# Will this change to a Trainium2 kernel pass its check?

The kernel runs 3 model parts in a row (beit, qwen317, starcoder3) on the 8 cores of one Trainium2 chip. It is written with Tile and Bass and kept as a source tree under src/, which a build step joins into one file. The check builds it, runs it in the instruction-level simulator with the race detector on, and compares the outputs with a reference. The source before the change passes.

## The change

~~~diff
--- a/src/beit/attn.py
+++ b/src/beit/attn.py
@@ -9,7 +9,7 @@
     return (s["a_pa"], (u + 1) // 4) if u % 4 == 3 else (s["a_pd"], u + 1 - (u + 1) // 4)
 def pe(k):
     nc, s, p, pT, v = k.nc.tensor, k.sem, k.sb("b_p"), k.sb("b_pT"), k.sb("b_v")
-    clock.spin(k, 3, 6)
+    clock.spin(k, 3, 3)
     nc.wait_ge(s["l_z"], 2)
     nc.wait_ge(s["l_qe"], 3 * TILES)
     nc.wait_ge(s["l_ve"], TILES)
--- a/src/beit/ln1.py
+++ b/src/beit/ln1.py
@@ -1,13 +1,13 @@
 from src.beit import fold, load
 from src.beit.config import FT, TILES
-from src.common import clock, consts, stream
+from src.common import clock, stream
 from src.common.counts import ROOT_LN1, STAT_LN1
 from src.common.kit import ACT, ADD, MUL, SUB
 SEMS = ("l_z", "l_st", "l_hn", "l_tr", "l_ev", "l_qk", "l_v", "l_qe", "l_ve")
 def dve(k):
     nc, s = k.nc.vector, k.sem
     x, bn, mv = k.sb("b_x"), k.sb("b_bn"), k.sb("b_mv")
-    for i in range(TILES + 4):
+    for i in range(TILES + 3):
         if i < TILES:
             stream.landed(k, nc, load.X[i])
             for c in range(2):
@@ -19,15 +19,12 @@
             normalize(k, 0)
         if 2 <= i <= TILES:
             normalize(k, i - 1)
+        if i == 2:
+            fold.bias_dve(k)
         if i == 3:
-            fold.bias_dve(k)
-        if i == 4:
             fold.value_dve(k)
-        if i == TILES + 3:
-            consts.vecs_dve(k, 1)
-            consts.vecs_dve(k, 2)
-        if i >= 4:
-            n = i - 4
+        if i >= 3:
+            n = i - 3
             nc.wait_ge(s["l_v"], n + 1)
             if n == 0:
                 nc.wait_ge(s["w_d"], 5)
@@ -48,12 +45,12 @@
         if i < TILES:
             nc.wait_ge(s["stat"], STAT_LN1 + i + 1)
             nc.activation(k.sb("b_rs")[:, i : i + 1], k.sb("b_mv")[:, i, 1:2], ACT.Sqrt, bias=k.sb("eps6")[:]).then_inc(s["root"], 1)
+        if i != 1 and i <= TILES:
+            n = max(i - 1, 0)
+            nc.wait_ge(s["l_tr"], n + 1)
+            nc.activation(hT[:, :, n * 128 : (n + 1) * 128], k.bank_bf(n % 2).rearrange("p (j t) -> p j t", j=FT), ACT.Copy).then_inc(s["l_ev"], 1)
         if i == 0:
             fold.scale_act(k)
-        if 2 <= i <= TILES + 1:
-            n = i - 2
-            nc.wait_ge(s["l_tr"], n + 1)
-            nc.activation(hT[:, :, n * 128 : (n + 1) * 128], k.bank_bf(n % 2).rearrange("p (j t) -> p j t", j=FT), ACT.Copy).then_inc(s["l_ev"], 1)
         if i >= 3:
             n = i - 3
             ps, at = k.bank(4 + n % 2), slice(n * 128, (n + 1) * 128)
@@ -77,13 +74,8 @@
         if i == 0:
             fold.bias_pe(k)
             clock.spin(k, 2, 4)
-        if i == 3:
+        if i == 2:
             fold.value_pe(k)
-        if i == TILES:
-            nc.wait_ge(s["w_d"], 5)
-            consts.pe(k, 1)
-            consts.pe(k, 2)
-            clock.spin(k, 3, 4)
         if i >= 1:
             n = i - 1
             if n == 0:
--- a/src/beit/load.py
+++ b/src/beit/load.py
@@ -2,15 +2,20 @@
 from src.beit.config import ORDER, SLOT, TILES
 from src.common.consts import VECS, column
 from src.common.kit import ADD, MUL
-WQKV, BV, SMALL, TOEP, WO, WUP, WDOWN, END = 1, 8, 9, 16, 17, 19, 20, 21
-X = (0, 4, 5, 6, 7)
+WQKV, BV, TOEP, WO, WUP, SMALL, WDOWN, END = 2, 8, 9, 10, 12, 13, 20, 21
+X = (0, 1, 5, 6, 7)
 SEMS = ("b_pre", "b_ga")
 def first_loads(k):
     x, wq = k.ins["beit_x"], k.sb("b_wqkv")
     tiles = [(k.sb("b_x")[:, i, :], x[i * 128 : (i + 1) * 128, :], None) for i in range(TILES)]
     weights = [(wq[:, n, :, :], by_eight(k.ins[f"beit_w_{name}"][:, :]), None) for n, name in enumerate(("q", "k", "v"))]
-    out = tiles[:1] + weights + tiles[1:]
+    out = tiles[:2] + weights + tiles[2:]
     out.append((k.sb("b_bv")[:], k.ins["beit_b_v"][:].partition_broadcast(128), None))
+    bias = k.ins["beit_pos_bias"]
+    out.append((k.sb("b_toep")[:], bass.AP(bias[:, :].tensor, 0, [[1, 128], [1279, 2], [1, 1152]]), None))
+    wo = rows(k, "beit_w_o")
+    out += [(k.sb("b_wo")[:, j : j + 4, :], wo[:, j : j + 4, :], None) for j in (0, 4)]
+    out.append((k.sb("b_wup")[:], rows(k, "beit_w_up"), None))
     assert len(out) == SMALL
     return out
 def loads(k, pid):
@@ -19,11 +24,6 @@
     for i in ORDER:
         a = SLOT[i]
         out.append((k.sb("b_xown")[a * 16 : (a + 1) * 16, :], x[bass.ds(pid * 16 + i * 128, 16), :], None))
-    bias = k.ins["beit_pos_bias"]
-    out.append((k.sb("b_toep")[:], bass.AP(bias[:, :].tensor, 0, [[1, 128], [1279, 2], [1, 1152]]), None))
-    wo = rows(k, "beit_w_o")
-    out += [(k.sb("b_wo")[:, j : j + 4, :], wo[:, j : j + 4, :], None) for j in (0, 4)]
-    out.append((k.sb("b_wup")[:], rows(k, "beit_w_up"), None))
     out.append((k.sb("b_wdown")[:], rows(k, "beit_w_down"), (("l_qe", 3 * TILES), ("l_ve", TILES))))
     assert len(out) == END - SMALL
     return out
--- a/src/common/counts.py
+++ b/src/common/counts.py
@@ -1,4 +1,4 @@
-SEMS = ("root", "flip", "stat", "sent", "first_sent", "end1", "end2", "end3", "end4", "end5")
+SEMS = ("root", "flip", "stat", "sent", "first_sent", "end2", "end3", "end4", "end5")
 ROOT_LN1, ROOT_LN2, ROOT_QIN, ROOT_QK, ROOT_QMLP, ROOT_STAR = 0, 5, 6, 8, 10, 12
 STAT_LN1, STAT_LN2, STAT_QMLP, STAT_STAR = 0, 5, 6, 8
 
--- a/src/main.py
+++ b/src/main.py
@@ -48,21 +48,20 @@
         k.y0_all = nc.dram_tensor("y0_all", [640, 1024], BF)
         k.y1_all = nc.dram_tensor("y1_all", [256, 2048], BF)
         k.sem = sems.take(tc, LOCAL, REMOTE)
-        used = [n for n in plan.tensors if n not in (*second.FIRST_USED, *third.FIRST_USED, *fourth.FIRST_USED)]
-        end1, end2, end3, end4, end5 = (k.sem[f"end{n}"] for n in (1, 2, 3, 4, 5))
-        with tc.tile_critical(name="attention", done={(end1, 1): k.memory(used)}):
+        used = [n for n in plan.tensors if n not in (*third.FIRST_USED, *fourth.FIRST_USED)]
+        end2, end3, end4, end5 = (k.sem[f"end{n}"] for n in (2, 3, 4, 5))
+        with tc.tile_critical(name="layers", done={(end2, 1): k.memory(used), (end2, 2): [k.y0_all[:, :], k.y1_all[:, :]]}):
             first.sp(k)
+            second.sp(k)
             first.pe(k)
+            second.pe(k)
             first.act(k)
+            second.act(k)
             first.dve(k)
+            second.dve(k)
             first.pool(k)
+            second.pool(k)
         rank = nc.partition_id([mybir.EngineType.SP, mybir.EngineType.Activation])
-        with tc.tile_critical(name="hidden", done={(end2, 1): k.memory(second.USED), (end2, 2): [k.y0_all[:, :], k.y1_all[:, :]]}):
-            second.sp(k)
-            second.pe(k)
-            second.act(k)
-            second.dve(k)
-            second.pool(k)
         with tc.If(rank == 0):
             nc.sync.dma_start(out=outs[0][:, :], in_=k.y0_all[:, :], max_dma_last_dim=1024)
             nc.sync.dma_start(out=outs[1][:, :], in_=k.y1_all[:, :], max_dma_last_dim=1024)
--- a/src/qwen/load.py
+++ b/src/qwen/load.py
@@ -1,23 +1,23 @@
 from src.beit.load import END as BEIT_END, rows
 from src.common.kit import MUL
 WQ = BEIT_END
-WGU = WQ + 1
+WKV = WQ + 1
+WGU = WKV + 2
 WO = WGU + 4
-WKV = WO + 1
-WGU2 = WKV + 2
+WGU2 = WO + 1
 WDOWN = WGU2 + 2
 END = WDOWN + 6
 GATE_UP = (WGU, WGU + 1, WGU + 2, WGU + 3, WGU2, WGU2 + 1)
-SEMS = ("q_small_in",)
+SEMS = ("q_small_in", "q_gain")
 def loads(k):
     mixed, normed, handed, joined = (("a_in", 80),), (("h_in1", 16),), (("y_in1", 16), ("ss_in1", 16)), (("h2_in0", 16),)
     def projection(name, lo, n, credits):
         return k.sb("q_wqkv")[:, :, lo : lo + n], rows(k, f"qwen317_w_{name}"), credits
     def gate_up(c, n, credits):
         return k.sb("q_wgu")[:, c, :, n * 256 : (n + 1) * 256], rows(k, f"qwen317_w_{('gate', 'up')[n]}")[:, :, c * 256 : (c + 1) * 256], credits
-    out = [projection("q", 0, 256, None), gate_up(0, 0, None), gate_up(0, 1, None), gate_up(1, 0, mixed), gate_up(1, 1, mixed),
-           (k.sb("q_wo")[:], rows(k, "qwen317_w_o"), normed), projection("k", 256, 128, normed), projection("v", 384, 128, normed),
-           gate_up(2, 0, handed), gate_up(2, 1, handed)]
+    out = [projection("q", 0, 256, None), projection("k", 256, 128, None), projection("v", 384, 128, None), gate_up(0, 0, None),
+           gate_up(0, 1, mixed), gate_up(1, 0, mixed), gate_up(1, 1, mixed), (k.sb("q_wo")[:], rows(k, "qwen317_w_o"), mixed),
+           gate_up(2, 0, normed), gate_up(2, 1, normed)]
     down = rows(k, "qwen317_w_down")
     out += [(k.sb("q_wdown")[:, m, :], down[:, m, :], handed if m < 3 else joined) for m in range(6)]
     assert len(out) == END - WQ
@@ -27,11 +27,17 @@
     for n, name in enumerate(("cos", "sin")):
         k.nc.sync.dma_start(out=k.sb("q_cs")[:, :, n, :], in_=k.ins[f"qwen317_{name}"][:, :].rearrange("(a p) c -> p a c", p=128)).then_inc(s, 16)
     for n, name in enumerate(("qn", "kn")):
-        k.nc.sync.dma_start(out=k.sb("q_gn")[:, n, :], in_=k.ins[f"qwen317_g_{name}"][:].partition_broadcast(128)).then_inc(s, 16)
+        k.nc.sync.dma_start(out=k.sb("q_gnrow")[0:1, n * 128 : (n + 1) * 128], in_=k.ins[f"qwen317_g_{name}"][:].unsqueeze(0)).then_inc(s, 16)
+def gains_pe(k):
+    k.nc.tensor.wait_ge(k.sem["q_small_in"], 64)
+    k.nc.tensor.matmul(k.bank(6)[:, 0:256], k.sb("ones")[0:1, :], k.sb("q_gnrow")[0:1, :], start=True, stop=True).then_inc(k.sem["q_gain"], 1)
+def gains_dve(k):
+    k.nc.vector.wait_ge(k.sem["q_gain"], 1)
+    k.nc.vector.tensor_copy(k.sb("q_gn")[:].rearrange("p n c -> p (n c)"), k.bank(6)[:, 0:256]).then_inc(k.sem["q_gain"], 1)
 def tables_pool(k):
     nc, cs, gn, tab = k.nc.gpsimd, k.sb("q_cs"), k.sb("q_gn"), k.sb("q_tab")
     nc.wait_ge(k.sem["o_d"], 13)
-    nc.wait_ge(k.sem["q_small_in"], 64)
+    nc.wait_ge(k.sem["q_gain"], 2)
     for t in range(4):
         half = slice(0, 64) if t in (0, 3) else slice(64, 128)
         for n, heads in enumerate((slice(0, 2), slice(2, 3))):
--- a/src/qwen/mlp.py
+++ b/src/qwen/mlp.py
@@ -12,6 +12,8 @@
     if a == 0:
         stream.landed(k, nc, load.GATE_UP[2 * c])
         stream.landed(k, nc, load.GATE_UP[2 * c + 1])
+    if u == 0:
+        nc.wait_ge(s["t_a"], 9)
     if u >= 2:
         nc.wait_ge(s["m_h"], u - 1)
     for j in range(FT):
--- a/src/qwen/plan.py
+++ b/src/qwen/plan.py
@@ -13,6 +13,7 @@
     assert end <= ACTS + 40_960
     attn3, end = stack(ACTS + 45_568, ("b_hg", (128, 2, 256), BF), ("q_mixT", (128, 2, 2, 128), BF))
     attn4, end = stack(ACTS + 49_152, ("q_tab", (128, 2, 4, 3, 64), F32))
+    gains, _ = stack(ACTS + 56_064, ("q_gnrow", (1, 256), BF))
     recv, end = stack(W1 + 35_328, ("q_recv_o", (128, 2, 2048), BF))
     assert end == W2
     recv2, _ = stack(W2, ("q_recv", (128, 2, 2048), BF))
@@ -25,5 +26,5 @@
                       *mlp.ROWS, ("r_sq", (128, 2, 256), F32), ("r_g", (128, 2, 384), F32), ("r_tok", (128, 2, 64), F32), ("r_rs", (128, 2, 16), F32),
                       ("s_mom", (128, 2, 48), F32), ("s_h", (128, 2, 384), BF))
     assert end <= ACTS + 58_880, end - ACTS
-    return weights + early + attn + attn2 + attn3 + attn4 + recv + recv2 + wide + turned + inputs + tok + part + acts
+    return weights + early + attn + attn2 + attn3 + attn4 + gains + recv + recv2 + wide + turned + inputs + tok + part + acts
 
--- a/src/sections/first.py
+++ b/src/sections/first.py
@@ -17,6 +17,9 @@
     clock.spin(k, 2, 3)
     b_ln1.pe(k)
     b_attn.pe(k)
+    consts.pe(k, 1)
+    consts.pe(k, 2)
+    q_load.gains_pe(k)
     b_oproj.pe(k)
     b_mlp.up_pe(k)
     for a in range(5):
@@ -77,9 +80,12 @@
     consts.dve(k)
     b_ln1.zeros_dve(k)
     b_ln1.dve(k)
+    b_attn.dve(k)
+    consts.vecs_dve(k, 1)
+    consts.vecs_dve(k, 2)
     consts.dve_late(k)
     b_load.small_dve(k)
-    b_attn.dve(k)
+    q_load.gains_dve(k)
     b_oproj.dve(k)
     for a in range(5):
         b_mlp.down_dve(k, a)
@@ -111,8 +117,8 @@
 def pool(k):
     consts.pool(k)
     b_fold.scale_pool(k)
+    b_attn.pool(k)
     b_oproj.residual_pool(k)
-    b_attn.pool(k)
     b_oproj.pool(k)
     q_load.tables_pool(k)
     for a in range(5):
@@ -130,10 +136,7 @@
     stream.issue(k, b_load.first_loads(k), 0)
     consts.loads(k, k.nc.sync, 1)
     consts.loads(k, k.nc.sync, 2)
+    q_load.small_sp(k)
     stream.issue(k, b_load.loads(k, k.nc.sync.partition_id()), b_load.SMALL)
-    q_load.small_sp(k)
     stream.issue(k, q_load.loads(k), b_load.END, b_load.END)
-    for name, count in (("x_o", 8), ("t_a", 9), ("x_d", 3), ("x_ed", 4), ("x_ea", 4), ("h2_in0", 16)):
-        k.nc.sync.wait_ge(k.sem[name], count)
-    k.nc.sync.nop().then_inc(k.sem["end1"], 1)
 
--- a/src/sections/second.py
+++ b/src/sections/second.py
@@ -6,9 +6,6 @@
 from src.star import mlp as s_mlp
 from src.star import norm as s_norm
 Q, S = q_mlp.M, s_mlp.M
-FIRST_USED = ("q_hx0", "q_hx1", "m_tok", "s_hx0", "s_hx1", "s_bup", "q_recv", "q_y1T", "q_y1", "m_hid", "m_silu", "s_mom", "s_t", "s_h", "s_h_all", "s_wup", "s_wdown", "s_bd", "s_res", "s_part", "s_recv", "s_xa", "s_xb", "s_xr")
-USED = (*FIRST_USED, "b_y0", "ident", "pick", "ones", "ones32", "twos32", "eps5", "eps6", "warm", "vecs2", "b_y0T", "q_recv_o", "q_h2T", "q_h2_all", "q_wgu", "q_wdown", "q_part", "q_x1T",
-        "r_sq", "r_g", "r_tok", "r_rs")
 def pe(k):
     q_mlp.up_pe(k, 0, lambda: q_oproj.sum_pe(k, 1))
     q_oproj.square_pe(k, 1)
~~~

## Review

The diff moves calls in pe, dve, pool and sp of src/sections/first.py and drops the end1 waits. Question: in what order do PE and ACT run their calls there?

~~~text
$ cat -n src/sections/first.py | sed -n '1,80p'
1	from src.beit import attn as b_attn
2	from src.beit import fold as b_fold
3	from src.beit import ln1 as b_ln1
4	from src.beit import load as b_load
5	from src.beit import mlp as b_mlp
6	from src.beit import oproj as b_oproj
7	from src.beit import tail as b_tail
8	from src.common import clock, consts, stream
9	from src.qwen import attn as q_attn
10	from src.qwen import load as q_load
11	from src.qwen import oproj as q_oproj
12	from src.qwen import qkv as q_qkv
13	def pe(k):
14	    k.nc.tensor.wait_ge(k.sem["c_pool"], 4)
15	    clock.spin(k, 3, 6)
16	    consts.pe(k, 0)
17	    clock.spin(k, 2, 3)
18	    b_ln1.pe(k)
19	    b_attn.pe(k)
20	    b_oproj.pe(k)
21	    b_mlp.up_pe(k)
22	    for a in range(5):
23	        b_mlp.down_pe(k, a)
24	        if a in (2, 3):
25	            b_tail.reduce_pe(k, a - 2)
26	        if a in (3, 4):
27	            b_tail.square_pe(k, a - 3)
28	    q_qkv.pe(k, 0, 0, 16)
29	    for a in (2, 3, 4):
30	        b_tail.reduce_pe(k, a)
31	    q_qkv.pe(k, 1, 0, 8)
32	    q_attn.turn_pe(k, 0)
33	    q_qkv.pe(k, 1, 8, 12)
34	    q_attn.scores_pe(k, 0)
35	    q_qkv.pe(k, 1, 12, 16)
36	    q_attn.weights_pe(k, 0)
37	    q_attn.mix_pe(k, 0)
38	    q_oproj.pe(k, 0, 0, 2)
39	    q_attn.turn_pe(k, 1)
40	    q_oproj.pe(k, 0, 2, 4)
41	    q_attn.scores_pe(k, 1)
42	    q_attn.weights_pe(k, 1)
43	    q_attn.mix_pe(k, 1)
44	    q_oproj.sum_pe(k, 0)
45	    q_oproj.pe(k, 1, 0, 2)
46	    q_oproj.square_pe(k, 0)
47	    q_oproj.pe(k, 1, 2, 4)
48	    for a in range(5):
49	        b_tail.rows_pe(k, a)
50	def act(k):
51	    b_load.gains(k, k.nc.scalar)
52	    consts.loads(k, k.nc.scalar, 0)
53	    b_ln1.act(k)
54	    b_attn.act(k)
55	    b_oproj.act(k)
56	    b_mlp.up_act(k)
57	    for a in range(5):
58	        b_mlp.down_act(k, a)
59	        if a in (2, 3):
60	            b_tail.square_act(k, a - 2)
61	        if a in (3, 4):
62	            b_tail.square_out(k, a - 3)
63	    k.warm("Sqrt", 5)
64	    q_qkv.root_act(k, 0)
65	    q_qkv.root_act(k, 1)
66	    q_qkv.empty_act(k, 0)
67	    q_attn.soft_act(k, 0)
68	    q_qkv.empty_act(k, 1)
69	    q_oproj.empty_act(k, 0)
70	    q_attn.soft_act(k, 1)
71	    k.warm("Sqrt", 2)
72	    q_oproj.rows_act(k, 0)
73	    q_oproj.empty_act(k, 1)
74	    for a in range(5):
75	        b_tail.rows_act(k, a)
76	def dve(k):
77	    consts.dve(k)
78	    b_ln1.zeros_dve(k)
79	    b_ln1.dve(k)
80	    consts.dve_late(k)
~~~

The result gave PE order (lines 13-49) and act order; DVE after line 80, pool and sp stay unprinted. The PE now runs consts.pe(k,1), consts.pe(k,2) and gains_pe between lines 19 and 20. From the diff: which banks do consts.pe and vecs_dve use, and which counts do they wait for or raise?

~~~text
$ cat -n src/common/consts.py | sed -n '1,80p'
1	from concourse import mybir
2	from src.common.kit import ADD, BF, F32, FREE
3	PACKS = (
4	    (("beit_b_q", 1), ("beit_b_k", 1)),
5	    (("beit_g_m", 8), ("beit_b_m", 8), ("beit_b_up", 4), ("beit_b_down", 8), ("beit_ls_m", 8)),
6	    (("qwen317_g_a", 16), ("qwen317_g_m", 16), ("starcoder3_g_m", 24), ("starcoder3_b_m", 24), ("starcoder3_b_up", 6)),
7	)
8	WIDTH = tuple(sum(n for _, n in pack) for pack in PACKS)
9	SEMS = ("c_pool", "c_d", "c_v0", "c_v1", "c_v2", "c_p")
10	VECS = (7, 8, 9)
11	PLACE = ((3, 600), (2, 0), (2, 64))
12	MASKED = -1e30
13	def rows():
14	    return [("ident", (128, 128), BF), ("flip", (128, 128), BF), ("pick", (128, 16), BF), ("spread", (128, 240), BF), ("ident32", (128, 128), F32), ("ones", (128, 128), BF),
15	            *((f"vecs{p}", (128, w), F32) for p, w in enumerate(WIDTH)),
16	            ("mask", (128, 128), BF), ("warm", (128, 8), F32), ("ones32", (128, 1), F32), ("twos32", (128, 1), F32), ("eps6", (128, 1), F32), ("eps5", (128, 1), F32)]
17	def column(k, name, j, n=1):
18	    for p, pack in enumerate(PACKS):
19	        at = 0
20	        for other, count in pack:
21	            if other == name:
22	                return k.sb(f"vecs{p}")[:, at + j : at + j + n]
23	            at += count
24	    raise KeyError(name)
25	def loads(k, engine, p):
26	    at = 0
27	    for name, n in PACKS[p]:
28	        src = k.ins[name][:].rearrange("(j f) -> j f", f=128)
29	        engine.dma_start(out=k.sb(f"vec_rows{p}")[at : at + n, :], in_=src).then_inc(k.sem[f"c_v{p}"], 16)
30	        at += n
31	def pool(k):
32	    nc, s = k.nc.gpsimd, k.sem["c_pool"]
33	    for name in ("ident", "flip", "mask"):
34	        nc.memset(k.sb(name)[:], 0.0).then_inc(s, 1)
35	    differ, least = mybir.AluOpType.not_equal, mybir.AluOpType.is_ge
36	    for n, (name, step, base, op, fill) in enumerate((("ident", -1, 0, differ, 1.0), ("flip", 1, -127, differ, 1.0), ("mask", -1, 0, least, MASKED))):
37	        t = k.sb(name)[:]
38	        nc.wait_ge(s, n + 1)
39	        nc.affine_select(out=t, in_=t, pattern=[[step, 128]], compare_op=op, fill=fill, base=base, channel_multiplier=1).then_inc(s, 1)
40	def dve(k):
41	    nc, s = k.nc.vector, k.sem
42	    for name, value in (("eps6", 1e-6), ("eps5", 1e-5), ("ones", 1.0), ("ones32", 1.0), ("twos32", 2.0), ("spread", 0.0)):
43	        nc.memset(k.sb(name)[:], value).then_inc(s["c_d"], 1)
44	def turned(k, p):
45	    return k.bank_bf(PLACE[p][0])[:, PLACE[p][1] : PLACE[p][1] + WIDTH[p]]
46	def vecs_dve(k, p):
47	    k.nc.vector.wait_ge(k.sem["c_p"], 3 if p else 1)
48	    k.nc.vector.tensor_copy(k.sb(f"vecs{p}")[:], turned(k, p)).then_inc(k.sem["c_d"], 1)
49	def dve_late(k):
50	    nc, s, ident = k.nc.vector, k.sem, k.sb("ident")
51	    nc.wait_ge(s["c_pool"], 4)
52	    nc.tensor_copy(k.sb("ident32")[:], ident[:]).then_inc(s["c_d"], 1)
53	    with k.nc.allow_low_precision("sums of zeros and one 1 are exact"):
54	        nc.tensor_reduce(k.sb("pick")[:], ident[:].rearrange("p (r q) -> p q r", q=16), axis=FREE, op=ADD).then_inc(s["c_d"], 1)
55	    nc.wait_ge(s["c_d"], 11)
56	    nc.tensor_copy(k.sb("spread")[:, 112:128], k.sb("pick")[:]).then_inc(s["c_d"], 1)
57	def pe(k, p):
58	    nc, s, n = k.nc.tensor, k.sem, WIDTH[p]
59	    nc.wait_ge(s["c_pool"], 4)
60	    nc.wait_ge(s[f"c_v{p}"], 16 * len(PACKS[p]))
61	    nc.transpose(turned(k, p), k.sb(f"vec_rows{p}")[0:n, :], k.sb("ident")[0:n, 0:n]).then_inc(s["c_p"], 1)
~~~

Both turns write bank 2 at columns 0 and 64 (PLACE, line 11), wait only for c_pool and c_v counts, and vecs_dve waits c_p 3. Nothing there waits for earlier readers of bank 2. From the diff's b_attn: which banks do its PE calls write, and which engines read them last?

~~~text
$ cat -n src/beit/attn.py | sed -n '1,80p'
1	from src.beit import load
2	from src.beit.config import ORDER, TILES
3	from src.common import clock, exchange, stream
4	from src.common.kit import ACT, FREE, MAX
5	UNITS, DEPTH = 2 * TILES, 3
6	SEMS = ("a_s", "a_max", "a_exp", "a_rec", "a_pt", "a_pd", "a_pa", "a_av", "a_mix", "a_sent")
7	REMOTE = ("a_in",)
8	def emptied(s, u):
9	    return (s["a_pa"], (u + 1) // 4) if u % 4 == 3 else (s["a_pd"], u + 1 - (u + 1) // 4)
10	def pe(k):
11	    nc, s, p, pT, v = k.nc.tensor, k.sem, k.sb("b_p"), k.sb("b_pT"), k.sb("b_v")
12	    clock.spin(k, 3, 6)
13	    nc.wait_ge(s["l_z"], 2)
14	    nc.wait_ge(s["l_qe"], 3 * TILES)
15	    nc.wait_ge(s["l_ve"], TILES)
16	    stream.landed(k, nc, load.TOEP)
17	    for u in range(DEPTH):
18	        scores(k, u)
19	    for u in range(UNITS):
20	        nc.wait_ge(s["a_exp"], u + 1)
21	        if u:
22	            nc.wait_ge(*emptied(s, u - 1))
23	        for c in range(TILES):
24	            tr = nc.transpose(k.bank_bf(6)[:, c * 128 : (c + 1) * 128], p[:, u % DEPTH, c * 128 : (c + 1) * 128], k.sb("ident")[:])
25	        tr.then_inc(s["a_pt"], 1)
26	        if u + DEPTH < UNITS:
27	            scores(k, u + DEPTH)
28	        nc.wait_ge(*emptied(s, u))
29	        if u:
30	            nc.wait_ge(s["a_mix"], u)
31	        head = u % 2 * 64
32	        for c in range(TILES):
33	            mm = nc.matmul(k.bank(7)[:, 0:64], pT[:, u % 2, c * 128 : (c + 1) * 128], v[:, c, head : head + 64], start=c == 0, stop=c == TILES - 1)
34	        mm.then_inc(s["a_av"], 1)
35	def scores(k, u):
36	    nc, i, head = k.nc.tensor, ORDER[u // 2], u % 2
37	    ps, u0 = banks(k, u), 512 - 128 * i
38	    for lo, hi in ((0, 512), (512, 640)):
39	        nc.matmul(ps[:, lo:hi], k.sb("flip")[:], k.sb("b_toep")[:, head, u0 + lo : u0 + hi], start=True, stop=False)
40	        mm = nc.matmul(ps[:, lo:hi], k.sb("b_qT")[:, head, i * 128 : (i + 1) * 128], k.sb("b_kT")[:, lo:hi], start=False, stop=True)
41	    mm.then_inc(k.sem["a_s"], 1)
42	def banks(k, u):
43	    return k.bank(2 * (u % DEPTH), 2)
44	def dve(k):
45	    nc, s = k.nc.vector, k.sem
46	    for u in range(-2, UNITS):
47	        if u + 2 < UNITS:
48	            n = u + 2
49	            nc.wait_ge(s["a_s"], n + 1)
50	            nc.tensor_reduce(k.sb("b_nmax")[:, n : n + 1], banks(k, n)[:, 0:640], axis=FREE, op=MAX, negate=True).then_inc(s["a_max"], 1)
51	        if u >= 0:
52	            nc.wait_ge(s["a_exp"], u + 1)
53	            nc.reciprocal(k.sb("b_rec")[:, u : u + 1], k.sb("b_sum")[:, u : u + 1]).then_inc(s["a_rec"], 1)
54	            if u % 4 != 3:
55	                nc.wait_ge(s["a_pt"], u + 1)
56	                if u >= 2:
57	                    nc.wait_ge(s["a_av"], u - 1)
58	                nc.tensor_copy(k.sb("b_pT")[:, u % 2, :], k.bank_bf(6)[:, 0:640]).then_inc(s["a_pd"], 1)
59	def act(k):
60	    nc, s = k.nc.scalar, k.sem
61	    for u in range(UNITS + 2):
62	        if u < UNITS:
63	            nc.wait_ge(s["a_max"], u + 1)
64	            if u >= DEPTH:
65	                nc.wait_ge(s["a_pt"], u - DEPTH + 1)
66	            nc.activation(k.sb("b_p")[:, u % DEPTH, :], banks(k, u)[:, 0:640], ACT.Exp, bias=k.sb("b_nmax")[:, u : u + 1],
67	                          accum_out=k.sb("b_sum")[:, u : u + 1]).then_inc(s["a_exp"], 1)
68	        if 1 <= u <= UNITS and u % 4 == 0:
69	            n = u - 1
70	            nc.wait_ge(s["a_pt"], n + 1)
71	            nc.wait_ge(s["a_av"], n - 1)
72	            nc.activation(k.sb("b_pT")[:, 1, :], k.bank_bf(6)[:, 0:640], ACT.Copy).then_inc(s["a_pa"], 1)
73	        if u >= 2:
74	            n = u - 2
75	            nc.wait_ge(s["a_av"], n + 1)
76	            nc.wait_ge(s["a_rec"], n + 1)
77	            nc.activation(k.sb("b_mix")[:, n // 2, n % 2 * 64 : n % 2 * 64 + 64], k.bank(7)[:, 0:64], ACT.Copy,
78	                          scale=k.sb("b_rec")[:, n : n + 1]).then_inc(s["a_mix"], 1)
79	def pool(k):
80	    for a in range(TILES):
~~~

Attention scores write banks 0 to 5 (line 43), line 24 writes bank 6, line 33 bank 7. Line 20 waits a_exp 10 and line 28 waits a_pd 8 for the last unit, before the moved turns and gains matmul. From first.py line 20, b_oproj follows: does its PE code overwrite banks 2 or 6 before DVE copies them, and what does residual_pool need?

~~~text
$ cat -n src/beit/oproj.py | sed -n '1,80p'
1	from src.beit import load
2	from src.beit.config import FT, OWN, TILES
3	from src.common import clock, exchange, stream
4	from src.common.consts import column
5	from src.common.counts import ROOT_LN2, STAT_LN2
6	from src.common.kit import ACT, ADD, MUL, SUB
7	SEMS = ("o_p", "o_d", "o_a", "o_xb", "h_sent")
8	RESIDUAL = 19
9	QUARTERS, QUARTER = 4, 256
10	REMOTE = ("h_in0", "h_in1")
11	HALF = FT // 2
12	PIECE = 4
13	def pe(k):
14	    nc, s, ident, mixo, h2 = k.nc.tensor, k.sem, k.sb("ident"), k.sb("b_mixo"), k.sb("b_h2")
15	    clock.spin(k, 5, 10)
16	    nc.wait_ge(s["a_in"], exchange.LANDED * TILES)
17	    turn(nc, (k.bank_bf(0), k.bank_bf(1)), mixo, ident, s["o_p"])
18	    nc.wait_ge(s["o_d"], 1)
19	    nc.wait_ge(s["o_a"], 1)
20	    for n in range(QUARTERS):
21	        for j in range(FT):
22	            if n == 0 and j % HALF == 0:
23	                stream.landed(k, nc, load.WO + j // HALF)
24	            mm = nc.matmul(quarter(k, n), k.sb("b_mixT")[:, j, :], k.sb("b_wo")[:, j, n * QUARTER : (n + 1) * QUARTER], start=j == 0, stop=j == FT - 1)
25	        mm.then_inc(s["o_p"], 1)
26	    turn(nc, (k.bank_bf(4), k.bank_bf(5)), h2, ident, s["o_p"], ((s["o_d"], 15), (s["o_a"], 2)))
27	    nc.wait_ge(s["o_d"], 12)
28	    for j in range(FT):
29	        t = nc.transpose(k.bank(6 + j // HALF)[:, j % HALF * OWN : (j % HALF + 1) * OWN], k.sb("b_x1")[:, j * 128 : (j + 1) * 128], k.sb("ident32")[0:OWN, 0:OWN])
30	        if j % HALF == HALF - 1:
31	            t.then_inc(s["o_p"], 1)
32	def quarter(k, n):
33	    return k.bank(n)[0:OWN, 0:QUARTER]
34	def residual_pool(k):
35	    nc, s, xb = k.nc.gpsimd, k.sem["o_xb"], k.sb("b_xb")
36	    nc.wait_ge(k.sem["l_ve"], TILES)
37	    for n in range(7):
38	        stream.landed(k, nc, load.SMALL + n)
39	    nc.tensor_tensor(xb[:], k.sb("b_bo")[:], k.sb("b_lsa")[:], MUL).then_inc(s, 1)
40	    nc.wait_ge(s, 1)
41	    nc.tensor_tensor(xb[:], xb[:], k.sb("b_xown")[:], ADD).then_inc(s, 1)
42	def turn(nc, banks, src, ident, done, ready=None):
43	    for j in range(FT):
44	        if ready and j % HALF == 0:
45	            nc.wait_ge(*ready[j // HALF])
46	        t = nc.transpose(banks[j // HALF][:, j % HALF * OWN : (j % HALF + 1) * OWN], src[:, j * 128 : (j + 1) * 128], ident[0:OWN, 0:OWN])
47	        if j % HALF == HALF - 1:
48	            t.then_inc(done, 1)
49	def dve(k):
50	    nc, s, x1, xb = k.nc.vector, k.sem, k.sb("b_x1"), k.sb("b_xb")
51	    bn, mv, rs = k.sb("b_bn")[0:OWN], k.sb("b_mv")[0:OWN], k.sb("b_rs")[0:OWN]
52	    nc.wait_ge(s["o_p"], 1)
53	    nc.tensor_copy(k.sb("b_mixT")[:, 0:HALF, :], k.bank_bf(0)[:, 0 : HALF * OWN].rearrange("p (j t) -> p j t", t=OWN)).then_inc(s["o_d"], 1)
54	    nc.wait_ge(s["o_xb"], 2)
55	    for n in range(QUARTERS):
56	        at = slice(n * QUARTER, (n + 1) * QUARTER)
57	        nc.wait_ge(s["o_p"], 3 + n)
58	        nc.tensor_tensor(x1[:, at], quarter(k, n), k.sb("b_lsa")[:, at], MUL).then_inc(s["o_d"], 1)
59	        nc.wait_ge(s["o_d"], 3 * n + 2)
60	        nc.tensor_tensor(x1[:, at], x1[:, at], xb[:, at], ADD).then_inc(s["o_d"], 1)
61	        nc.wait_ge(s["o_d"], 3 * n + 3)
62	        nc.bn_stats(out=bn[:, n // 2, n % 2, :], in_=x1[:, at]).then_inc(s["o_d"], 1)
63	    nc.wait_ge(s["o_d"], 13)
64	    nc.bn_aggr(out=mv[:, 0, :], in_=bn[:, 0:2, :, :].rearrange("p a b c -> p (a b) c")).then_inc(s["stat"], 1)
65	    nc.wait_ge(s["root"], ROOT_LN2 + 1)
66	    nc.reciprocal(rs[:, 0:1], rs[:, 0:1]).then_inc(s["flip"], 1)
67	    nc.wait_ge(s["flip"], ROOT_LN2 + 1)
68	    nc.scalar_tensor_tensor(rs[:, 1:2], mv[:, 0, 0:1], -1.0, rs[:, 0:1], MUL, MUL).then_inc(s["o_d"], 1)
69	    nc.tensor_scalar(k.sb("b_h2")[:, 0:512], x1[:, 0:512], mv[:, 0, 0:1], rs[:, 0:1], SUB, MUL).then_inc(s["o_d"], 1)
70	    nc.wait_ge(s["o_p"], 7)
71	    for j in range(HALF):
72	        nc.tensor_scalar(k.sb("b_h2T")[:, j, :], k.bank_bf(4)[:, j * OWN : (j + 1) * OWN], column(k, "beit_g_m", j), column(k, "beit_b_m", j), MUL, ADD).then_inc(s["o_d"], 1)
73	    for h in range(2):
74	        nc.wait_ge(s["o_p"], 9 + h)
75	        src = k.bank(6 + h)[:, 0 : HALF * OWN].rearrange("p (j a q) -> p a j q", j=HALF, q=16)
76	        out = k.sb("b_xbT")[:, :, h * HALF : (h + 1) * HALF, :]
77	        for a in range(TILES):
78	            bias = k.sb("b_bdl")[:, h * HALF : (h + 1) * HALF].unsqueeze(2).to_broadcast([128, HALF, 16])
79	            nc.tensor_tensor(out[:, a, :, :], src[:, a, :, :], bias, ADD).then_inc(s["o_d"], 1)
80	def act(k):
~~~

The lines closed it: PE writes bank 2 only after o_d 1 (line 18), raised on DVE at line 53 after the moved copies; residual_pool needs l_ve and loads SMALL to SMALL+6. From consts.py: who waits for c_d, c_p, o_xb, SMALL, VECS, end1, or uses q_gn, and do moved copies change a count someone relies on?

~~~text
$ grep -rnE '"c_d"|"c_p"|"end1"|o_xb|VECS|q_gn|vec_rows|\bENGINE_ONLY\b|w_d"|\.SMALL|RESIDUAL|l_z"' src
src/qwen/plan.py:8:    early, end = stack(TAIL, ("q_ss", (16, 2), F32), ("q_ss_all", (128, 2), F32), ("q_cs", (128, 2, 2, 64), BF), ("q_gn", (128, 2, 128), BF))
src/qwen/load.py:30:        k.nc.sync.dma_start(out=k.sb("q_gn")[:, n, :], in_=k.ins[f"qwen317_g_{name}"][:].partition_broadcast(128)).then_inc(s, 16)
src/qwen/load.py:32:    nc, cs, gn, tab = k.nc.gpsimd, k.sb("q_cs"), k.sb("q_gn"), k.sb("q_tab")
src/sections/first.py:133:    stream.issue(k, b_load.loads(k, k.nc.sync.partition_id()), b_load.SMALL)
src/sections/first.py:138:    k.nc.sync.nop().then_inc(k.sem["end1"], 1)
src/common/counts.py:1:SEMS = ("root", "flip", "stat", "sent", "first_sent", "end1", "end2", "end3", "end4", "end5")
src/common/consts.py:9:SEMS = ("c_pool", "c_d", "c_v0", "c_v1", "c_v2", "c_p")
src/common/consts.py:10:VECS = (7, 8, 9)
src/common/consts.py:29:        engine.dma_start(out=k.sb(f"vec_rows{p}")[at : at + n, :], in_=src).then_inc(k.sem[f"c_v{p}"], 16)
src/common/consts.py:43:        nc.memset(k.sb(name)[:], value).then_inc(s["c_d"], 1)
src/common/consts.py:47:    k.nc.vector.wait_ge(k.sem["c_p"], 3 if p else 1)
src/common/consts.py:48:    k.nc.vector.tensor_copy(k.sb(f"vecs{p}")[:], turned(k, p)).then_inc(k.sem["c_d"], 1)
src/common/consts.py:52:    nc.tensor_copy(k.sb("ident32")[:], ident[:]).then_inc(s["c_d"], 1)
src/common/consts.py:54:        nc.tensor_reduce(k.sb("pick")[:], ident[:].rearrange("p (r q) -> p q r", q=16), axis=FREE, op=ADD).then_inc(s["c_d"], 1)
src/common/consts.py:55:    nc.wait_ge(s["c_d"], 11)
src/common/consts.py:56:    nc.tensor_copy(k.sb("spread")[:, 112:128], k.sb("pick")[:]).then_inc(s["c_d"], 1)
src/common/consts.py:61:    nc.transpose(turned(k, p), k.sb(f"vec_rows{p}")[0:n, :], k.sb("ident")[0:n, 0:n]).then_inc(s["c_p"], 1)
src/beit/mlp.py:3:from src.beit.oproj import PIECE, RESIDUAL
src/beit/mlp.py:18:            nc.wait_ge(s["o_d"], RESIDUAL + 2 * TILES)
src/beit/attn.py:13:    nc.wait_ge(s["l_z"], 2)
src/beit/plan.py:10:    packs, _ = stack(ACTS + 55_296, ("vec_rows0", (128, 128), BF), ("vec_rows1", (128, 128), BF), ("vec_rows2", (128, 128), BF))
src/beit/fold.py:4:from src.common.consts import VECS, column
src/beit/fold.py:6:SEMS = ("w_pool", "w_act", "w_b", "w_d")
src/beit/fold.py:13:    nc.wait_ge(s["w_d"], 1)
src/beit/fold.py:20:    nc.wait_ge(s["w_d"], 1)
src/beit/fold.py:26:    nc.wait_ge(s["w_d"], 1)
src/beit/fold.py:37:    nc.wait_ge(s["w_d"], 4)
src/beit/fold.py:43:    nc.tensor_copy(k.sb("b_g32")[:], k.sb("b_gb")[:, 0, :]).then_inc(s["w_d"], 1)
src/beit/fold.py:48:    nc.wait_ge(s["c_d"], VECS[0])
src/beit/fold.py:49:    nc.tensor_scalar(k.sb("b_q8")[:], k.bank(3)[:, 0:1], column(k, "beit_b_q", 0), 0.125, ADD, MUL).then_inc(s["w_d"], 1)
src/beit/fold.py:50:    nc.tensor_scalar(k.sb("b_kb")[:], k.bank(3)[:, 1:2], column(k, "beit_b_k", 0), 0.0, ADD, ADD).then_inc(s["w_d"], 1)
src/beit/fold.py:51:    nc.tensor_copy(k.sb("b_vrow")[0:1, :], k.bank(3)[0:1, 128:256]).then_inc(s["w_d"], 1)
src/beit/fold.py:56:    nc.tensor_tensor(k.sb("b_bvb")[:], k.bank(2)[:, 0:128], k.sb("b_bv")[:], ADD).then_inc(s["w_d"], 1)
src/beit/load.py:3:from src.common.consts import VECS, column
src/beit/load.py:39:    nc.wait_ge(k.sem["c_d"], VECS[1])
src/beit/ln1.py:6:SEMS = ("l_z", "l_st", "l_hn", "l_tr", "l_ev", "l_qk", "l_v", "l_qe", "l_ve")
src/beit/ln1.py:33:                nc.wait_ge(s["w_d"], 5)
src/beit/ln1.py:44:        k.nc.vector.memset(k.sb("b_qT")[other, head, :], 0.0).then_inc(k.sem["l_z"], 1)
src/beit/ln1.py:62:                nc.wait_ge(s["w_d"], 3)
src/beit/ln1.py:83:            nc.wait_ge(s["w_d"], 5)
(45 lines in all)
~~~

Line 23 of oproj.py and the diff tie waits to stream positions that were renumbered. Question: how do issue and landed map a stream position to a semaphore count?

~~~text
$ cat -n src/common/stream.py | sed -n '1,60p'
1	from src.common.sems import RING
2	RUN = 512
3	def names():
4	    return [f"ring{n}" for n in range(RING)]
5	def issue(k, loads, first, first_short=1 << 30):
6	    sp = k.nc.sync
7	    for n, (out, src, credit) in enumerate(loads, first):
8	        if n >= RING:
9	            sp.wait_ge(k.sem[f"ring{n % RING}"], 16 * (n // RING))
10	        long = n >= first_short and len(src.shape) == 2 and src.shape[1] > RUN
11	        for name, count in credit or ():
12	            sp.wait_ge(k.sem[name], count)
13	        sp.dma_start(out=out, in_=src, max_dma_last_dim=RUN if long else None).then_inc(k.sem[f"ring{n % RING}"], 16)
14	def landed(k, engine, n):
15	    engine.wait_ge(k.sem[f"ring{n % RING}"], 16 * (n // RING + 1))
~~~

The printed count waits hold VECS[1] 8 and vecs0 7; the list was cut at 40 of 45. Ring waits map position to ring n mod RING. plan.py line 10 puts vec_rows at ACTS+55,296 and vec_rows1 and vec_rows2 are now read after attention. Question: which tiles in src/beit/plan.py share those bytes, or the TAIL bytes of q_cs?

~~~text
$ cat -n src/beit/plan.py | sed -n '1,60p'
1	from src.common.arena import stack
2	from src.common.kit import BF, F32
3	from src.common.layout import ACTS, TAIL, W1
4	def plan():
5	    weights, _ = stack(W1, ("b_toep", (128, 2, 1152), BF), ("b_wqkv", (128, 3, 8, 128), BF), ("b_wo", (128, 8, 1024), BF),
6	                       ("b_wup", (128, 8, 512), BF), ("b_wdown", (128, 4, 1024), BF))
7	    folded, _ = stack(W1 + 35_328, ("b_wf", (128, 3, 8, 128), BF), ("b_bvb", (128, 128), F32), ("b_vrow", (1, 128), F32), ("b_one", (1, 128), F32),
8	                      ("b_kb", (128, 1), F32))
9	    weights2, _ = stack(ACTS + 40_960, ("b_p", (128, 3, 640), BF))
10	    packs, _ = stack(ACTS + 55_296, ("vec_rows0", (128, 128), BF), ("vec_rows1", (128, 128), BF), ("vec_rows2", (128, 128), BF))
11	    first, _ = stack(ACTS, ("b_x", (128, 5, 1024), BF), ("b_hT", (128, 8, 640), BF))
12	    attn, end = stack(ACTS + 20_480, ("b_qT", (128, 2, 640), BF), ("b_kT", (128, 640), BF), ("b_v", (128, 5, 128), BF),
13	                      ("b_pT", (128, 2, 640), BF), ("b_mix", (128, 5, 128), BF), ("b_gb", (128, 2, 8), BF), ("b_g32", (128, 8), F32))
14	    assert end <= ACTS + 30_720
15	    ring, _ = stack(ACTS + 30_720, ("b_h", (128, 5, 1024), BF))
16	    mlp, _ = stack(ACTS, ("b_h2T_all", (128, 8, 8, 80), BF), ("b_recv", (128, 5, 1024), BF), ("b_part", (128, 5, 1024), BF),
17	                   ("b_hidT", (128, 4, 640), BF), ("b_h2", (80, 1024), BF), ("b_h2T", (128, 8, 80), BF))
18	    keep, end = stack(ACTS + 40_960, ("b_x1", (80, 1024), F32), ("b_xb", (80, 1024), F32), ("b_bo", (80, 1024), BF),
19	                      ("b_lsa", (80, 1024), BF), ("b_mixo", (80, 1024), BF), ("b_mixT", (128, 8, 80), BF), ("b_bv", (128, 128), BF),
20	                      ("b_xown", (80, 1024), BF), ("b_bn", (128, 5, 2, 6), F32), ("b_mv", (128, 5, 2), F32), ("b_rs", (128, 5), F32),
21	                      ("b_nmax", (128, 10), F32), ("b_sum", (128, 10), F32), ("b_rec", (128, 10), F32), ("b_q8", (128, 1), F32),
22	                      ("b_bdl", (128, 8), F32), ("b_lsmT", (128, 8), F32), ("b_xbT", (128, 5, 8, 16), F32), ("b_y0T", (128, 5, 128), BF),
23	                      ("b_ytmp", (128, 2, 8, 16), F32), ("b_ysq", (128, 2, 128), BF), ("b_y0", (128, 5, 128), BF))
24	    assert end <= TAIL, end - ACTS
25	    return weights + weights2 + packs + folded + first + attn + ring + mlp + keep
~~~

The grep showed q_gn and q_cs at TAIL from qwen/plan.py line 8, and small_sp now fills q_cs before the beit small loads. Question: which tiles lie at the bytes that q_gnrow and q_tab take?

~~~text
$ cat -n src/qwen/plan.py | sed -n '1,30p'
1	from src.common import mlp
2	from src.common.arena import stack
3	from src.common.kit import BF, F32
4	from src.common.layout import ACTS, TAIL, W1, W2
5	def plan():
6	    weights, end = stack(W2, ("q_wqkv", (128, 16, 512), BF), ("q_wo", (128, 2, 2048), BF), ("q_wgu", (128, 3, 16, 512), BF), ("q_wdown", (128, 6, 2048), BF))
7	    assert end == ACTS
8	    early, end = stack(TAIL, ("q_ss", (16, 2), F32), ("q_ss_all", (128, 2), F32), ("q_cs", (128, 2, 2, 64), BF), ("q_gn", (128, 2, 128), BF))
9	    attn, end = stack(ACTS + 20_480, ("q_un", (128, 2, 512), F32), ("q_rope", (128, 4, 3, 64), F32), ("q_qk", (128, 2, 3, 128), BF), ("q_qkT", (128, 2, 3, 128), BF))
10	    assert end == ACTS + 30_720
11	    attn2, end = stack(ACTS + 34_816, ("q_junk", (128, 3, 128), BF), ("q_v", (128, 2, 128), BF), ("q_p", (128, 2, 2, 256), BF), ("q_pT", (128, 2, 4, 128), BF),
12	                       ("q_small", (128, 64), F32))
13	    assert end <= ACTS + 40_960
14	    attn3, end = stack(ACTS + 45_568, ("b_hg", (128, 2, 256), BF), ("q_mixT", (128, 2, 2, 128), BF))
15	    attn4, end = stack(ACTS + 49_152, ("q_tab", (128, 2, 4, 3, 64), F32))
16	    recv, end = stack(W1 + 35_328, ("q_recv_o", (128, 2, 2048), BF))
17	    assert end == W2
18	    recv2, _ = stack(W2, ("q_recv", (128, 2, 2048), BF))
19	    wide, _ = stack(ACTS, ("q_h_all", (128, 2, 8, 256), BF), ("q_h2_all", (128, 2, 8, 256), BF))
20	    turned = stack(ACTS + 8_192, ("q_hT0", (128, 16, 128), BF))[0] + stack(ACTS + 30_720, ("q_hT1", (128, 16, 128), BF))[0]
21	    inputs, _ = stack(ACTS + 28_672, ("q_hx0", (128, 16, 128), BF), ("q_hx1", (128, 16, 128), BF))
22	    tok, _ = stack(TAIL + 64, ("m_tok", (128, 2, 256), BF))
23	    part, _ = stack(ACTS, ("q_part", (128, 2, 2048), BF))
24	    acts, end = stack(ACTS + 40_960, ("q_x1T", (128, 2, 256), F32), ("q_h2T", (128, 2, 256), BF), ("q_y1T", (128, 2, 384), BF), ("q_y1", (128, 2, 256), BF),
25	                      *mlp.ROWS, ("r_sq", (128, 2, 256), F32), ("r_g", (128, 2, 384), F32), ("r_tok", (128, 2, 64), F32), ("r_rs", (128, 2, 16), F32),
26	                      ("s_mom", (128, 2, 48), F32), ("s_h", (128, 2, 384), BF))
27	    assert end <= ACTS + 58_880, end - ACTS
28	    return weights + early + attn + attn2 + attn3 + attn4 + recv + recv2 + wide + turned + inputs + tok + part + acts
~~~

keep puts b_mixT at ACTS+55,296 to 56,576 (45,056+4,096+2,048×3 to 55,296), exactly over vec_rows and q_gnrow. DVE writes the first half of b_mixT after o_p 1, behind the PE readers. No tile of the beit plan lies at TAIL. The diff shifts ln1 by one pass: do the printed waits of its three engines (DVE, ACT, PE) still run forward?

~~~text
$ cat -n src/beit/ln1.py | sed -n '8,87p'
8	    nc, s = k.nc.vector, k.sem
9	    x, bn, mv = k.sb("b_x"), k.sb("b_bn"), k.sb("b_mv")
10	    for i in range(TILES + 4):
11	        if i < TILES:
12	            stream.landed(k, nc, load.X[i])
13	            for c in range(2):
14	                nc.bn_stats(out=bn[:, i, c, :], in_=x[:, i, c * 512 : (c + 1) * 512]).then_inc(s["l_st"], 1)
15	            nc.wait_ge(s["l_st"], 2 * i + 2)
16	            nc.bn_aggr(out=mv[:, i, :], in_=bn[:, i, :, :]).then_inc(s["stat"], 1)
17	        if i == 0:
18	            fold.first_dve(k)
19	            normalize(k, 0)
20	        if 2 <= i <= TILES:
21	            normalize(k, i - 1)
22	        if i == 3:
23	            fold.bias_dve(k)
24	        if i == 4:
25	            fold.value_dve(k)
26	        if i == TILES + 3:
27	            consts.vecs_dve(k, 1)
28	            consts.vecs_dve(k, 2)
29	        if i >= 4:
30	            n = i - 4
31	            nc.wait_ge(s["l_v"], n + 1)
32	            if n == 0:
33	                nc.wait_ge(s["w_d"], 5)
34	            nc.tensor_tensor(k.sb("b_v")[:, n, :], k.bank(6 + n % 2)[:, 0:128], k.sb("b_bvb")[:], ADD).then_inc(s["l_ve"], 1)
35	def normalize(k, n):
36	    nc, s, rs = k.nc.vector, k.sem, k.sb("b_rs")[:, n : n + 1]
37	    nc.wait_ge(s["root"], ROOT_LN1 + n + 1)
38	    nc.reciprocal(rs, rs).then_inc(s["flip"], 1)
39	    nc.wait_ge(s["flip"], ROOT_LN1 + n + 1)
40	    nc.tensor_scalar(k.sb("b_h")[:, n, :], k.sb("b_x")[:, n, :], k.sb("b_mv")[:, n, 0:1], rs, SUB, MUL).then_inc(s["l_hn"], 1)
41	def zeros_dve(k):
42	    for head in range(2):
43	        other = slice(64 - head * 64, 128 - head * 64)
44	        k.nc.vector.memset(k.sb("b_qT")[other, head, :], 0.0).then_inc(k.sem["l_z"], 1)
45	def act(k):
46	    nc, s, hT = k.nc.scalar, k.sem, k.sb("b_hT")
47	    for i in range(TILES + 3):
48	        if i < TILES:
49	            nc.wait_ge(s["stat"], STAT_LN1 + i + 1)
50	            nc.activation(k.sb("b_rs")[:, i : i + 1], k.sb("b_mv")[:, i, 1:2], ACT.Sqrt, bias=k.sb("eps6")[:]).then_inc(s["root"], 1)
51	        if i == 0:
52	            fold.scale_act(k)
53	        if 2 <= i <= TILES + 1:
54	            n = i - 2
55	            nc.wait_ge(s["l_tr"], n + 1)
56	            nc.activation(hT[:, :, n * 128 : (n + 1) * 128], k.bank_bf(n % 2).rearrange("p (j t) -> p j t", j=FT), ACT.Copy).then_inc(s["l_ev"], 1)
57	        if i >= 3:
58	            n = i - 3
59	            ps, at = k.bank(4 + n % 2), slice(n * 128, (n + 1) * 128)
60	            nc.wait_ge(s["l_qk"], 2 * n + 2)
61	            if n == 0:
62	                nc.wait_ge(s["w_d"], 3)
63	            for head in range(2):
64	                own = slice(head * 64, head * 64 + 64)
65	                nc.activation(k.sb("b_qT")[own, head, at], ps[own, 0:128], ACT.Identity, bias=k.sb("b_q8")[own], scale=0.125).then_inc(s["l_qe"], 1)
66	            nc.activation(k.sb("b_kT")[:, at], ps[:, 128:256], ACT.Identity, bias=k.sb("b_kb")[:]).then_inc(s["l_qe"], 1)
67	def pe(k):
68	    nc, s, h, hT, w = k.nc.tensor, k.sem, k.sb("b_h"), k.sb("b_hT"), k.sb("b_wf")
69	    for i in range(TILES + 1):
70	        if i < TILES:
71	            nc.wait_ge(s["l_hn"], i + 1)
72	            if i >= 2:
73	                nc.wait_ge(s["l_ev"], i - 1)
74	            for j in range(FT):
75	                t = nc.transpose(k.bank_bf(i % 2)[:, j * 128 : (j + 1) * 128], h[:, i, j::FT], k.sb("ident")[:])
76	            t.then_inc(s["l_tr"], 1)
77	        if i == 0:
78	            fold.bias_pe(k)
79	            clock.spin(k, 2, 4)
80	        if i == 3:
81	            fold.value_pe(k)
82	        if i == TILES:
83	            nc.wait_ge(s["w_d"], 5)
84	            consts.pe(k, 1)
85	            consts.pe(k, 2)
86	            clock.spin(k, 3, 4)
87	        if i >= 1:
~~~

All waits printed in ln1 run forward: act at i=0 needs l_tr 1, raised by PE after normalize(0); fold.first_dve and the PE lines after 87 stay open. The diff joins both critical sections and drops the end1 gate. Question: what do PE, ACT and DVE run first in src/sections/second.py?

~~~text
$ cat -n src/sections/second.py | sed -n '8,87p'
8	Q, S = q_mlp.M, s_mlp.M
9	FIRST_USED = ("q_hx0", "q_hx1", "m_tok", "s_hx0", "s_hx1", "s_bup", "q_recv", "q_y1T", "q_y1", "m_hid", "m_silu", "s_mom", "s_t", "s_h", "s_h_all", "s_wup", "s_wdown", "s_bd", "s_res", "s_part", "s_recv", "s_xa", "s_xb", "s_xr")
10	USED = (*FIRST_USED, "b_y0", "ident", "pick", "ones", "ones32", "twos32", "eps5", "eps6", "warm", "vecs2", "b_y0T", "q_recv_o", "q_h2T", "q_h2_all", "q_wgu", "q_wdown", "q_part", "q_x1T",
11	        "r_sq", "r_g", "r_tok", "r_rs")
12	def pe(k):
13	    q_mlp.up_pe(k, 0, lambda: q_oproj.sum_pe(k, 1))
14	    q_oproj.square_pe(k, 1)
15	    q_mlp.up_pe(k, 1)
16	    mlp.turn_pe(k, Q, 0)
17	    q_mlp.up_pe(k, 2)
18	    mlp.turn_pe(k, Q, 1)
19	    mlp.down_pe(k, Q, 0, lambda: mlp.turn_pe(k, Q, 2))
20	    q_mlp.up_pe(k, 3)
21	    q_mlp.up_pe(k, 4)
22	    mlp.turn_pe(k, Q, 3)
23	    s_norm.sum_pe(k, 0)
24	    q_mlp.up_pe(k, 5, lambda: s_norm.total_pe(k, 0))
25	    mlp.turn_pe(k, Q, 4)
26	    mlp.down_pe(k, Q, 1, lambda: mlp.turn_pe(k, Q, 5))
27	    s_mlp.up_pe(k, 0)
28	    s_mlp.up_pe(k, 1)
29	    s_norm.rows_pe(k, 0)
30	    mlp.turn_pe(k, S, 0)
31	    s_mlp.up_pe(k, 2, lambda: s_norm.sum_pe(k, 1))
32	    mlp.turn_pe(k, S, 1)
33	    s_norm.total_pe(k, 1)
34	    mlp.down_pe(k, S, 0, lambda: mlp.turn_pe(k, S, 2))
35	    s_norm.rows_pe(k, 1)
36	def act(k):
37	    q_oproj.rows_act(k, 1)
38	    k.warm("Silu", 3)
39	    for u in (0, 1, 2):
40	        q_mlp.up_act(k, u)
41	    mlp.down_act(k, Q, 0)
42	    q_mlp.up_act(k, 3)
43	    q_mlp.up_act(k, 4)
44	    s_norm.out_act(k, 0)
45	    s_norm.root_act(k, 0)
46	    k.warm("Silu", 6)
47	    q_mlp.up_act(k, 5)
48	    mlp.down_act(k, Q, 1)
49	    s_norm.rows_act(k, 0)
50	    k.warm("Gelu_apprx_tanh", 4)
51	    for u in (0, 1):
52	        s_mlp.up_act(k, u)
53	    s_norm.out_act(k, 1)
54	    s_mlp.up_act(k, 2)
55	    s_norm.root_act(k, 1)
56	    k.warm("Gelu_apprx_tanh", 5)
57	    mlp.down_act(k, S, 0)
58	    s_norm.rows_act(k, 1)
59	def dve(k):
60	    mlp.order_dve(k, Q, 0)
61	    q_oproj.rows_dve(k, 1)
62	    q_oproj.norm_dve(k, 1)
63	    q_mlp.up_dve(k, 0)
64	    q_mlp.up_dve(k, 1)
65	    mlp.turn_dve(k, Q, 0)
66	    q_mlp.up_dve(k, 2)
67	    mlp.turn_dve(k, Q, 1)
68	    mlp.turn_dve(k, Q, 2)
69	    mlp.down_dve(k, Q, 0)
70	    mlp.order_dve(k, Q, 1)
71	    q_mlp.up_dve(k, 3)
72	    q_mlp.up_dve(k, 4)
73	    mlp.turn_dve(k, Q, 3)
74	    s_norm.out_dve(k, 0)
75	    s_norm.moments_dve(k, 0)
76	    s_norm.norm_dve(k, 0)
77	    q_mlp.up_dve(k, 5)
78	    mlp.turn_dve(k, Q, 4)
79	    mlp.turn_dve(k, Q, 5)
80	    mlp.down_dve(k, Q, 1)
81	    mlp.order_dve(k, S, 0)
82	    s_norm.order_dve(k, 0)
83	    mlp.turn_dve(k, S, 0)
84	    s_norm.out_dve(k, 1)
85	    mlp.turn_dve(k, S, 1)
86	    s_norm.moments_dve(k, 1)
87	    mlp.turn_dve(k, S, 2)
~~~

PE runs q_mlp.up_pe(0), with q_oproj.sum_pe(1) inside, right after b_tail.rows_pe; DVE opens with mlp.order_dve; SP lines lie past line 87, so the star loads stay open. The diff adds a t_a 9 wait for u 0. Question: which banks and tiles do up_pe, up_act and up_dve touch?

~~~text
$ cat -n src/qwen/mlp.py | sed -n '1,50p'
1	from src.common import stream
2	from src.common.kit import ACT, MUL
3	from src.common.mlp import CHUNK, CHUNKS, ordered
4	from src.qwen import load
5	from src.qwen.config import FT
6	class M:
7	    arrived, gathered, input, tiles, order = "h2_in", "q_h2_all", "q_hx", FT, 0
8	    down, down_load, part, recv = "q_wdown", load.WDOWN, "q_part", "q_recv"
9	    unit, half, first, chunks, sent = 0, 0, 0, 4, 32
10	def up_pe(k, u, halfway=None):
11	    nc, s, a, c = k.nc.tensor, k.sem, u // CHUNKS, u % CHUNKS
12	    if a == 0:
13	        stream.landed(k, nc, load.GATE_UP[2 * c])
14	        stream.landed(k, nc, load.GATE_UP[2 * c + 1])
15	    if u >= 2:
16	        nc.wait_ge(s["m_h"], u - 1)
17	    for j in range(FT):
18	        ordered(k, M, a, j)
19	        if halfway and j == FT // 2:
20	            halfway()
21	        mm = nc.matmul(k.bank(u % 2), k.sb(f"q_hx{a}")[:, j, :], k.sb("q_wgu")[:, c, j, :], start=j == 0, stop=j == FT - 1)
22	    mm.then_inc(s["m_u"], 1)
23	def up_act(k, u):
24	    nc, s = k.nc.scalar, k.sem
25	    nc.wait_ge(s["m_u"], u + 1)
26	    if u >= 2:
27	        nc.wait_ge(s["m_h"], u - 1)
28	    nc.activation(k.sb("m_silu")[:, u % 2, :], k.bank(u % 2)[:, 0:CHUNK], ACT.Silu).then_inc(s["m_s"], 1)
29	def up_dve(k, u):
30	    nc, s = k.nc.vector, k.sem
31	    nc.wait_ge(s["m_s"], u + 1)
32	    if u >= 2:
33	        nc.wait_ge(s["m_t"], u - 1)
34	    nc.tensor_tensor(k.sb("m_tok")[:, u % 2, :], k.bank(u % 2)[:, CHUNK : 2 * CHUNK], k.sb("m_silu")[:, u % 2, :], MUL).then_inc(s["m_h"], 1)
~~~

up_pe writes bank u % 2, bank 0 for u 0 and bank 1 for u 1, and m_tok follows m_s. The last PE work before it is b_tail.rows_pe for a 0 to 4 (first.py line 49). Question: in which banks does rows_pe write, who empties them, and does t_a 9 cover those readers for banks 0 and 1?

~~~text
$ cat -n src/beit/tail.py | sed -n '20,99p'
20	def bank(k, a):
21	    return k.bank((0, 1, 6, 7, 5)[a])
22	def reduce_dve(k, a):
23	    nc, s, tmp = k.nc.vector, k.sem, k.sb("b_ytmp")[:, a % 2, :, :]
24	    nc.wait_ge(s["t_p"], SUM[a])
25	    if a >= 2:
26	        nc.wait_ge(s["t_d"], 2 * a - 2)
27	    scale = k.sb("b_lsmT")[:].unsqueeze(2).to_broadcast([128, FT, 16])
28	    nc.tensor_tensor(tmp, bank(k, a)[:, 0:128].rearrange("p (j q) -> p j q", q=16), scale, MUL).then_inc(s["t_d"], 1)
29	    nc.wait_ge(s["t_d"], 2 * a + 1)
30	    nc.tensor_tensor(k.sb("b_y0T")[:, a, :], tmp.rearrange("p j q -> p (j q)"), k.sb("b_xbT")[:, a, :, :].rearrange("p j q -> p (j q)"), ADD).then_inc(s["t_d"], 1)
31	def square_act(k, a):
32	    nc, s = k.nc.scalar, k.sem
33	    nc.wait_ge(s["t_d"], 2 * a + 2)
34	    nc.activation(k.sb("b_ysq")[:, a, :], k.sb("b_y0T")[:, a, :], ACT.Square).then_inc(s["t_a"], 1)
35	def square_pe(k, a):
36	    nc, s = k.nc.tensor, k.sem
37	    nc.wait_ge(s["t_a"], a + 1)
38	    nc.wait_ge(s["d_ea" if a else "d_ed"], 3)
39	    for j in range(FT):
40	        mm = nc.matmul(k.bank(4 + a)[0:16, 0:1], k.sb("b_ysq")[:, a, j * 16 : (j + 1) * 16], k.sb("ones")[:, 0:1], start=j == 0, stop=j == FT - 1)
41	    mm.then_inc(s["t_p"], 1)
42	def square_out(k, a):
43	    nc, s = k.nc.scalar, k.sem
44	    nc.wait_ge(s["t_p"], a + 3)
45	    nc.activation(k.sb("q_ss")[:, a : a + 1], k.bank(4 + a)[0:16, 0:1], ACT.Copy).then_inc(s["t_a"], 1)
46	def gain_dve(k, a):
47	    nc, s = k.nc.vector, k.sem
48	    nc.wait_ge(s["t_d"], 2 * a + 2)
49	    out = k.sb("b_hg")[:, a, :].rearrange("p (n c) -> p n c", n=2)
50	    for n in range(2):
51	        op = nc.tensor_tensor(rows.tiles(out[:, n, :]), rows.tiles(k.sb("b_y0T")[:, a, :]), rows.each_token(column(k, "qwen317_g_a", 8 * n, 8), 8), MUL)
52	    op.then_inc(s["t_g"], 1)
53	def early_pool(k, a):
54	    k.nc.gpsimd.wait_ge(k.sem["t_g"], a + 1)
55	    exchange.spread(k, k.sb("q_h_all")[:, a, :, :], k.sb("b_hg")[:, a, :], "R p t -> S p R t", f"y_in{a}", "y_sent")
56	def square_pool(k, a):
57	    k.nc.gpsimd.wait_ge(k.sem["t_a"], a + 3)
58	    exchange.spread(k, k.sb("q_ss_all")[:, a : a + 1], k.sb("q_ss")[:, a : a + 1], "R q c -> S (R q) c", f"ss_in{a}", "y_sent")
59	def rows_pe(k, a):
60	    nc, s = k.nc.tensor, k.sem
61	    nc.wait_ge(s["t_d"], 2 * a + 2)
62	    nc.wait_ge(s["q_un"], 2)
63	    if a >= 2:
64	        nc.wait_ge(s["t_a"], a + 3)
65	    nc.transpose(k.bank_bf(a % 2)[:, 0:128], k.sb("b_y0T")[:, a, :], k.sb("ident")[:]).then_inc(s["t_p"], 1)
66	def rows_act(k, a):
67	    nc, s = k.nc.scalar, k.sem
68	    nc.wait_ge(s["t_p"], a + 8)
69	    nc.activation(k.sb("b_y0")[:, a, :], k.bank_bf(a % 2)[:, 0:128], ACT.Copy).then_inc(s["t_a"], 1)
70	def rows_pool(k):
71	    def place(a):
72	        tile = k.y0_all[ORDER[a] * 128 : ORDER[a] * 128 + 128, :]
73	        return lambda rank: tile[16 * rank : 16 * rank + 16, :].rearrange("q (j f) -> j q f", j=FT)
74	    k.nc.gpsimd.wait_ge(k.sem["t_a"], 9)
75	    exchange.to_first(k, [(place(a), k.sb("b_y0")[:, a, :]) for a in range(TILES)], "y0_in")
~~~

The lines answered it: rows_pe writes bank a % 2, rows_act empties it, and t_a reaches 9 from 2 square_act, 2 square_out and 5 rows_act increments, so banks 0 and 1 are empty before u 0. Still unread: the SP loads of second.py with their credits, fold.py's bodies and ln1 after line 87.

## Verdict

1. The change moves the constant turns after attention, spreads the q/k gains by a matmul in bank 6, shortens the ln1 pipeline, reorders loads and joins two critical sections, dropping end1.
2. Banks 2 and 6: attn.py line 20 (a_exp 10) and line 28 (a_pd 8) free them before the turns and the gains matmul. oproj.py line 18 holds the writes to bank 2 until o_d 1, which DVE raises after its copies. The bank 6 transposes wait for o_d 12. Closed.
3. Memory: vec_rows and q_gnrow lie at ACTS+55,296 to 56,576, exactly under b_mixT. DVE fills its half after o_p 1, behind the PE readers; the ACT half likely waits for o_p 2 (unread). q_tab ends at ACTS+55,296 and starts after o_d 13.
4. ln1: the printed waits run forward; act at i=0 needs l_tr 1. fold.first_dve is unread, so a cycle there stays open and unlikely.
5. Joined sections: end1 kept tail rows and MLP apart. rows_pe writes banks 0 and 1; t_a totals 2+2+5=9, so the new wait in up_pe covers every rows_act read before banks 0 and 1 are rewritten. This is the heaviest risk read, and it holds.
6. Open: star loads once stood behind end1 (x_o 8 among its waits). Their credits were not read; they likely carry their own, since SP also stops at h2_in0 16. Weighed as open, the result is still likely a pass.

Forecast: passes.

## The check

~~~text
tile_stack_beit_qwen317_starcoder3.py: 37 modules, 1741 lines
Relative error of output 0 in the simulator: 3.366e-03
Relative error of output 1 in the simulator: 4.791e-03
Relative error of output 2 in the simulator: 5.373e-03
1 passed
~~~

## What the pass rests on

The check passed with relative errors 3.366e-03, 4.791e-03 and 5.373e-03, so the forecast held, though the star loads and fold.py stayed unread. With the end1 gate gone, the t_a 9 wait in up_pe stands between the tail rows and bank 0. Question: does taking it away alone make the check fail, and by which detector?

src/qwen/mlp.py up_pe waits for t_a 9 at u 0, so that rows_act has copied the transposes of rows_pe out of banks 0 and 1 before the matmuls overwrite them. The removed end1 gate did this before. Without the wait, PE passes from the transpose of a 4 in bank 0 to the first matmul into bank 0, while rows_act may still be reading there for b_y0. The printed waits of up_pe name no ACT count for those reads, so the race detector should find PE writing against an ACT read.

~~~diff
--- a/src/qwen/mlp.py
+++ b/src/qwen/mlp.py
@@ -12,8 +12,6 @@
     if a == 0:
         stream.landed(k, nc, load.GATE_UP[2 * c])
         stream.landed(k, nc, load.GATE_UP[2 * c + 1])
-    if u == 0:
-        nc.wait_ge(s["t_a"], 9)
     if u >= 2:
         nc.wait_ge(s["m_h"], u - 1)
     for j in range(FT):
~~~

Data race: the race detector likely reports the ACT read of bank 0 in b_tail.rows_act against the PE matmul of q_mlp.up_pe at u 0.

~~~text
tile_stack_beit_qwen317_starcoder3.py: 37 modules, 1739 lines
E   concourse.bass_interp.WorkerRaceCondition: Worker process crashed during simulation: 1 (exit code 1), 2 (exit code 1), 3 (exit code 1), 4 (exit code 1), 5 (exit code 1), 6 (exit code 1), 7 (exit code 1)
E   Worker 1 raised bass_rust.PsumBankConflict: PSUM bank conflict (core 0): PE WRITE(psum_all) and the earlier Activation READ(psum_all) both use PSUM bank 0, partitions 0-31, and nothing orders them: the earlier instruction is Activation instruction #110 and engine PE is only synchronized with Activation instructions through #108. Two engines may not access one 2048-byte PSUM bank within the same 32-partition quadrant at the same time, reads included and whether or not their bytes overlap (here partitions 0-127 on Activation and 0-127 on PE): the bank is one single-ported RAM per partition and the hardware does not arbitrate. On trn2 the NEFF runs to completion and NRT reports TRAINIUM_NC_ERROR_TYPE_PSUM_COLLISION (NRT_EXEC_COMPLETED_WITH_ERR, code 1004), a colliding read can return corrupted data and a colliding Activation or DVE write is mostly dropped; measured for every pairing of a PE write, an Activation read or write and a DVE read or write in one block, clean across quadrants and across banks. Order the two with a semaphore wait, or put them on different banks. (neuron-cc's
E   Prior Instruction I-2153 : ACT Activation wait:S[t_p]>=12 out=[dt.bfloat16@timed_kernel/b_y0_161_set+512:[[640, 128], [1, 128]]] in=[dt.bfloat16@psum_all_set:[[8192, 128], [1, 128]], 0, 1, 0] func=ActivationFunctionType.Copy  update:S[t_a]++1 layer=timed_kernel
E   Current Instruction I-1487 :  PE Matmult wait:S[m_o]>=1 out=[dt.float32@psum_all_set:[[4096, 128], [1, 512]]] in=[dt.bfloat16@timed_kernel/q_wgu_164_set:[[24576, 128], [1, 512]], dt.bfloat16@timed_kernel/q_hx0_189_set:[[2048, 128], [1, 128]]] start_tensor_calc=True stop_tensor_calc=False tile_size=(128, 128) tile_position=(0, 0)  layer=timed_kernel
E   Prior READ AP: PhysicalAccessPattern(ap=[[8192, 128], [1, 128]], offset=0, dtype=dt.bfloat16, dynamic_ap_info=None, memref='psum_all', memsetref='psum_all_set', shape_register=None, bass_ap=None)
E   Current WRITE AP: PhysicalAccessPattern(ap=[[4096, 128], [1, 512]], offset=0, dtype=dt.float32, dynamic_ap_info=None, memref='psum_all', memsetref='psum_all_set', shape_register=None, bass_ap=None)
E   Prior Instruction Traceback:
E     File "test_sim_stack_beit_qwen317_starcoder3.py", line 1161, in test_tile_stack_beit_qwen317_starcoder3
E       _rtest()
E     File "test_sim_stack_beit_qwen317_starcoder3.py", line 867, in test_tile_stack_beit_qwen317_starcoder3
E       _ret = tile_stack_beit_qwen317_starcoder3_kernel(tc, ins, outs)
E     File "src/main.py:58, in tile_stack_beit_qwen317_starcoder3_kernel
E       sections_first__act(k)
E     File "src/sections/first.py:78, in sections_first__act
E       beit_tail__rows_act(k, a)
E     File "src/beit/tail.py:69, in beit_tail__rows_act
E       nc.activation(k.sb("b_y0")[:, a, :], k.bank_bf(a % 2)[:, 0:128], common_kit__ACT.Copy).then_inc(s["t_a"], 1)
E   Current Instruction Traceback:
E     File "test_sim_stack_beit_qwen317_starcoder3.py", line 1161, in test_tile_stack_beit_qwen317_starcoder3
E       _rtest()
E     File "test_sim_stack_beit_qwen317_starcoder3.py", line 867, in test_tile_stack_beit_qwen317_starcoder3
E       _ret = tile_stack_beit_qwen317_starcoder3_kernel(tc, ins, outs)
E     File "src/main.py:57, in tile_stack_beit_qwen317_starcoder3_kernel
E       sections_second__pe(k)
E     File "src/sections/second.py:10, in sections_second__pe
E       qwen_mlp__up_pe(k, 0, lambda: qwen_oproj__sum_pe(k, 1))
E     File "src/qwen/mlp.py:21, in qwen_mlp__up_pe
E       mm = nc.matmul(k.bank(u % 2), k.sb(f"q_hx{a}")[:, j, :], k.sb("q_wgu")[:, c, j, :], start=j == 0, stop=j == qwen_config__FT - 1)
E   (The other workers' errors are in this exception's `raised`, and on stderr.)
1 failed
~~~

## Why

In src/beit/tail.py, rows_pe transposes b_y0T into bank a % 2 and rows_act copies it out, raising t_a; two square_act, two square_out and five rows_act increments make 9. In src/qwen/mlp.py, up_pe waits for t_a 9 at u 0 before its matmul overwrites bank 0. With only that wait removed, the run failed with PsumBankConflict: the PE write and the rows_act read for a 4 were unordered. The runs do not isolate the other parts of the change, such as the later constant turns in bank 2 or the shortened ln1 pipeline. In the source before, SP waited for t_a 9 ahead of end1, the first section's done count; in the version that passed, PE waited for it directly, and with neither in place the bank 0 reuse failed.

Read before the verdict: src/sections/first.py:1-80, src/common/consts.py:1-80, src/beit/attn.py:1-80, src/beit/oproj.py:1-80, src/common/stream.py:1-60, src/beit/plan.py:1-60, src/qwen/plan.py:1-30, src/beit/ln1.py:8-87, src/sections/second.py:8-87, src/qwen/mlp.py:1-50, src/beit/tail.py:20-99.
